# Will this change to a Trainium2 kernel pass its check?

The kernel runs 3 model parts in a row (siglip, confl, internlm) on the 8 cores of one Trainium2 chip. It is written with Tile and Bass and kept as a source tree under src/, which a build step joins into one file. The check builds it, runs it in the instruction-level simulator with the race detector on, and compares the outputs with a reference. The source before the change passes.

## The change

~~~diff
--- a/src/schedule.py
+++ b/src/schedule.py
@@ -17,43 +17,42 @@
     sg_attn.attention(e)
     sg_proj.residual_in(e)
     sg_ffn.prepare(e)
-    keep_warm(e, 6, 18)
+    keep_warm(e, 6, 4)
     e.stream.after(e.sg.mixr)
     cache.load_keys(e, range(0, 8))
     sg_proj.project(e)
     cf_load.vectors(e)
     il_load.vectors(e)
-    cf_load.rotary(e)
     e.stream.after(e.sg.hall1)
     cf_load.weights_qkv(e)
     cache.load_values(e, range(0, 2))
-    cache.load_keys(e, range(8, 10))
+    cache.load_keys(e, range(8, 11))
     cf_load.diagonals(e, range(0, 1))
-    keep_warm(e, 7, 1)
+    keep_warm(e, 7, 4)
     sg_ffn.up(e)
     cf_load.diagonals(e, range(1, 2))
     sg_ffn.down(e)
     cf_ffn.prepare(e, "f1", e.cf.f1up, 6)
-    keep_warm(e, 6, 5)
+    keep_warm(e, 7, 6)
     sg_ffn.total(e)
 def confl(e):
     cf_ffn.norm_first(e)
     cf_load.diagonals(e, range(2, 5))
-    cache.turn_keys(e, range(0, 5), by_act=True)
-    keep_warm(e, 5, 4)
+    cache.turn_keys(e, range(0, 4), by_act=True)
+    keep_warm(e, 5, 2)
     e.stream.after(e.cf.hall1)
     cf_load.weights_out(e)
     il_load.angles(e)
     cf_ffn.first(e)
     cf_qkv.prepare(e)
+    cf_load.rotary(e)
     cf_load.diagonals(e, range(5, 7))
-    cache.turn_keys(e, range(5, 8), by_act=True)
+    cache.turn_keys(e, range(4, 6), by_act=True)
     cf_ffn.total(e)
     cf_qkv.normed(e)
     cf_qkv.halo(e)
-    cache.turn_keys(e, range(8, 10), by_act=True)
+    cache.turn_keys(e, range(6, 11), by_act=True)
     cf_load.diagonals(e, range(7, 8))
-    keep_warm(e, 5, 4)
     e.stream.after(e.cf.hall1)
     cf_load.weights_pw1(e, 0)
     cf_load.weights_pw1(e, 1)
@@ -67,7 +66,7 @@
     sg_ffn.send(e)
     cf_proj.project(e)
     e.stream.after(e.cf.mixr)
-    cache.load_keys(e, range(10, 16))
+    cache.load_keys(e, range(11, 16))
     cf_load.weights_ffn2(e)
     sg_ffn.store(e)
     cf_qkv.release(e)
@@ -77,14 +76,14 @@
     conv.taps(e)
     conv.finish(e)
     cf_ffn.norm_second(e)
-    cache.turn_keys(e, range(10, 16))
+    cache.turn_keys(e, range(11, 16))
     il_qkv.merge(e, range(0, 5))
-    keep_warm(e, 5, 4)
+    keep_warm(e, 5, 2)
+    e.stream.after(e.cf.hall1)
+    cache.load_values(e, range(2, 3))
     last.ahead(e)
     il_qkv.merge(e, range(5, 8))
     last.ahead_down(e)
-    e.stream.after(e.cf.recvz)
-    cache.load_values(e, range(2, 3))
     last.others(e)
     last.norm_ahead(e)
     last.others_end(e)
~~~

## Review

The diff moves cf_load.rotary, shifts keys loads and turns, and waits hall1 instead of recvz before load_values. This look reads lines 1-80 of src/schedule.py to see the order around the hunks that fall there. Which calls stand between the old and the new place of cf_load.rotary, and between the loads and turns of keys?

~~~text
$ cat -n src/schedule.py | sed -n '1,80p'
1	from src.common import consts
2	from src.common.order import keep_warm
3	from src.confl import attn as cf_attn, conv, ffn as cf_ffn, last, load as cf_load, out as cf_out, proj as cf_proj, qkv as cf_qkv
4	from src.internlm import attn as il_attn, cache, load as il_load, out as il_out, qkv as il_qkv
5	from src.siglip import attn as sg_attn, ffn as sg_ffn, load as sg_load, proj as sg_proj, qkv as sg_qkv
6	def siglip(e):
7	    sg_load.first(e)
8	    e.pid_dve = e.nc.vector.partition_id()
9	    keep_warm(e, 5, 12)
10	    sg_qkv.head(e)
11	    e.pid_pool = e.nc.gpsimd.partition_id()
12	    sg_load.weights(e)
13	    cf_load.weights_ffn1(e)
14	    cf_load.rows(e)
15	    il_load.rows(e)
16	    consts.edges(e)
17	    sg_attn.attention(e)
18	    sg_proj.residual_in(e)
19	    sg_ffn.prepare(e)
20	    keep_warm(e, 6, 18)
21	    e.stream.after(e.sg.mixr)
22	    cache.load_keys(e, range(0, 8))
23	    sg_proj.project(e)
24	    cf_load.vectors(e)
25	    il_load.vectors(e)
26	    cf_load.rotary(e)
27	    e.stream.after(e.sg.hall1)
28	    cf_load.weights_qkv(e)
29	    cache.load_values(e, range(0, 2))
30	    cache.load_keys(e, range(8, 10))
31	    cf_load.diagonals(e, range(0, 1))
32	    keep_warm(e, 7, 1)
33	    sg_ffn.up(e)
34	    cf_load.diagonals(e, range(1, 2))
35	    sg_ffn.down(e)
36	    cf_ffn.prepare(e, "f1", e.cf.f1up, 6)
37	    keep_warm(e, 6, 5)
38	    sg_ffn.total(e)
39	def confl(e):
40	    cf_ffn.norm_first(e)
41	    cf_load.diagonals(e, range(2, 5))
42	    cache.turn_keys(e, range(0, 5), by_act=True)
43	    keep_warm(e, 5, 4)
44	    e.stream.after(e.cf.hall1)
45	    cf_load.weights_out(e)
46	    il_load.angles(e)
47	    cf_ffn.first(e)
48	    cf_qkv.prepare(e)
49	    cf_load.diagonals(e, range(5, 7))
50	    cache.turn_keys(e, range(5, 8), by_act=True)
51	    cf_ffn.total(e)
52	    cf_qkv.normed(e)
53	    cf_qkv.halo(e)
54	    cache.turn_keys(e, range(8, 10), by_act=True)
55	    cf_load.diagonals(e, range(7, 8))
56	    keep_warm(e, 5, 4)
57	    e.stream.after(e.cf.hall1)
58	    cf_load.weights_pw1(e, 0)
59	    cf_load.weights_pw1(e, 1)
60	    cf_load.weights_pw2(e)
61	    cf_qkv.qkv(e)
62	    arrived = cf_attn.attention(e)
63	    cf_proj.window(e)
64	    sg_ffn.turned(e)
65	    keep_warm(e, 5, 6)
66	    arrived(hold=True)
67	    sg_ffn.send(e)
68	    cf_proj.project(e)
69	    e.stream.after(e.cf.mixr)
70	    cache.load_keys(e, range(10, 16))
71	    cf_load.weights_ffn2(e)
72	    sg_ffn.store(e)
73	    cf_qkv.release(e)
74	    conv.gate(e)
75	    il_load.weights_qkv(e)
76	    cf_ffn.prepare(e, "f2", e.cf.f2up, 0)
77	    conv.taps(e)
78	    conv.finish(e)
79	    cf_ffn.norm_second(e)
80	    cache.turn_keys(e, range(10, 16))
~~~

Lines 26 and 48-49 show rotary moving from before the siglip hall1 wait to after cf_qkv.prepare; line 80 shows late turns. From the diff's names rotary, load_keys, load_values and turn_keys: where are they defined and which other lines of src/ name a rotary tile?

~~~text
$ grep -rnE 'def (rotary|load_keys|load_values|turn_keys|keep_warm|after|vectors|diagonals|angles|ahead|ahead_down)\b|rotary|\brot\b|\.(cos|sin)\b' src
src/schedule.py:26:    cf_load.rotary(e)
src/internlm/attn.py:12:    def after(op):
src/internlm/cache.py:3:def load_keys(e, chunks):
src/internlm/cache.py:7:def turn_keys(e, chunks, by_act=False):
src/internlm/cache.py:27:def load_values(e, chunks):
src/internlm/load.py:5:def vectors(e):
src/internlm/load.py:7:def angles(e):
src/internlm/load.py:9:    e.stream.whole(*[(t, e.ins["internlm_" + n][:, :].to_broadcast([128, 64])) for n, t in (("cos", s.cos), ("sin", s.sin))])
src/internlm/qkv.py:60:        for t, tab in ((s.t1, s.cos), (s.t2, s.sin)):
src/internlm/qkv.py:72:        done[dv.at()] = aps(s.qT, s.t2, s.cos, s.sin) + banks(e, 0, 3)
src/common/stream.py:21:    def after(self, tile):
src/common/order.py:34:def keep_warm(e, bank, n, ahead=()):
src/confl/last.py:22:def ahead(e):
src/confl/last.py:47:def ahead_down(e):
src/confl/load.py:14:def vectors(e):
src/confl/load.py:22:def rotary(e):
src/confl/load.py:25:    done = {(po, 2): aps(s.cst, s.rep), (pe, 2): aps(s.rep, e.c.ident_b) + banks(e, 6, 7), (dv, 2): aps(s.cos, s.sin) + banks(e, 6, 7)}
src/confl/load.py:27:        for n, dst in enumerate((s.cos, s.sin)):
src/confl/load.py:38:def diagonals(e, blocks):
src/confl/qkv.py:31:        (dv, 5): aps(s.k), (dv, 8): aps(s.q0), (dv, 9): aps(s.q1), (dv, 10): aps(s.rall, s.qraw, s.t1, s.t2, s.cos, s.sin) + banks(e, 3, 4, 5, 6, 7),
src/confl/qkv.py:54:            nc.vector.tensor_tensor(s.t1[:, i, :], s.qraw[:, i, :], s.cos[:], OP.mult).then_inc(dv, 1)
src/confl/qkv.py:56:            nc.vector.tensor_tensor(s.t2[:, i, :], A.f32(6 + n, 512), s.sin[:], OP.mult).then_inc(dv, 1)
src/siglip/norm_in.py:27:    def after(op):
~~~

The hits place rotary at src/confl/load.py:22 with banks 6 and 7 in its done table, and its tables s.cos and s.sin read at src/confl/qkv.py:54 and 56. From those hits this look opens load.py. Which instructions, engines, tiles and banks does rotary hold, and how do vectors and diagonals stand to it?

~~~text
$ cat -n src/confl/load.py | sed -n '1,62p'
1	from concourse import mybir
2	from src.common import consts
3	from src.common.order import aps, banks, sems
4	from src.common.stream import blocks
5	from src.confl.config import COL2, SCALE, TAPS, VEC, VEC2
6	OP = mybir.AluOpType
7	def rows(e):
8	    s, i = e.cf, e.ins
9	    e.stream.rows(s.rows, [(i["confl_" + n][:], 8, 128) for n in VEC])
10	    e.nc.gpsimd.memset(s.rows2[:], 0.0)
11	    e.stream.rows(s.rows2, [(i["confl_" + n][:], r, 128) for n, r in VEC2])
12	    e.stream.load(s.rows3, [(s.rows3[0:120, :], i["confl_taps"].rearrange("j (k p) -> (j k) p", p=128))])
13	    e.stream.load(s.cst, [(s.cst[:, n, :, :], i["confl_" + c].rearrange("(t p) f -> p t f", p=128)) for n, c in enumerate(("cos", "sin"))])
14	def vectors(e):
15	    nc, s = e.nc, e.cf
16	    consts.columns(e, 7, s.cols, s.rows, 128)
17	    consts.columns(e, 6, s.cols2, s.rows2, 34)
18	    consts.columns(e, 7, s.taps, s.rows3, 120)
19	    nc.vector.tensor_copy(s.b16[:], s.cols[:])
20	    b_q = s.cols2[:, COL2["b_q"] : COL2["b_q"] + 1]
21	    nc.vector.tensor_scalar(b_q, b_q, SCALE, None, op0=OP.mult)
22	def rotary(e):
23	    nc, s, A = e.nc, e.cf, e.A
24	    pe, dv, po = sems(e, "pe", "dv", "po")
25	    done = {(po, 2): aps(s.cst, s.rep), (pe, 2): aps(s.rep, e.c.ident_b) + banks(e, 6, 7), (dv, 2): aps(s.cos, s.sin) + banks(e, 6, 7)}
26	    with e.tc.tile_critical(done=done):
27	        for n, dst in enumerate((s.cos, s.sin)):
28	            for t in range(4):
29	                rep = s.rep[:, n, t, :].rearrange("p (q f) -> p q f", q=4)
30	                op = nc.gpsimd.tensor_copy(rep, s.cst[:, n, t, :].unsqueeze(1).to_broadcast([128, 4, 32]))
31	            op.then_inc(po, 1)
32	            nc.tensor.wait_ge(po, n + 1)
33	            for t in range(4):
34	                op = nc.tensor.transpose(A.bf(6 + n, 4, 128)[:, t, :], s.rep[:, n, t, :], e.c.ident_b[:])
35	            op.then_inc(pe, 1)
36	            nc.vector.wait_ge(pe, n + 1)
37	            nc.vector.tensor_copy(dst[:], A.bf(6 + n, 512)).then_inc(dv, 1)
38	def diagonals(e, blocks):
39	    nc, s, dv = e.nc, e.cf, e.sem["dv"]
40	    with e.tc.tile_critical(done={(dv, 1): aps(*[s.diag[k] for k in blocks], s.taps, e.c.ident_b)}):
41	        for k in blocks:
42	            for j in range(TAPS):
43	                op = nc.vector.tensor_scalar(s.diag[k][:, j, :], e.c.ident_b[:], s.taps[:, 8 * j + k : 8 * j + k + 1], None, op0=OP.mult)
44	        op.then_inc(dv, 1)
45	def weights_ffn1(e):
46	    s, i = e.cf, e.ins
47	    e.stream.whole((s.f1up, blocks(i["confl_w_f1up"])), (s.f1down, blocks(i["confl_w_f1down"])))
48	def weights_qkv(e):
49	    s, i = e.cf, e.ins
50	    e.stream.load(s.wqkv, [(s.wqkv[:, :, j * 128 : (j + 1) * 128], blocks(i["confl_w_" + n])) for j, n in enumerate("qkv")])
51	def weights_out(e):
52	    e.stream.whole((e.cf.wo, blocks(e.ins["confl_w_o"])))
53	def weights_pw1(e, half):
54	    w = (e.cf.pw1a, e.cf.pw1b)[half]
55	    e.stream.whole((w, blocks(e.ins["confl_w_pw1"])[:, 4 * half : 4 * half + 4, :]))
56	def weights_pw2(e):
57	    e.stream.whole((e.cf.pw2, blocks(e.ins["confl_w_pw2"])))
58	def weights_ffn2(e):
59	    s, i = e.cf, e.ins
60	    e.stream.whole((s.f2up, blocks(i["confl_w_f2up"])), (s.f2down, blocks(i["confl_w_f2down"])))
~~~

The grep that preceded shows load_keys at line 3, turn_keys at line 7 and load_values at line 27 of src/internlm/cache.py. From the diff's cache calls this look opens that file. Which tiles, banks and engines do the key loads and turns use, and does a chunk number select an offset, or a parity, that 4, 6 or 11 as a bound could upset?

~~~text
$ cat -n src/internlm/cache.py | sed -n '1,45p'
1	from src.common.order import aps, banks, sems
2	CHUNKS, RUN = 16, 8
3	def load_keys(e, chunks):
4	    past = e.ins["internlm_k_past"].rearrange("b o s e -> (b o s) e")
5	    for c in chunks:
6	        e.stream.whole((e.il.KT[c], past[c * 1024 : c * 1024 + 1024, :].rearrange("(p j) e -> p j e", j=RUN)))
7	def turn_keys(e, chunks, by_act=False):
8	    nc, A = e.nc, e.A
9	    pe, dv, ac = sems(e, "pe", "dv", "ac")
10	    for c in chunks:
11	        kt, bank = e.il.KT[c], 6 + c % 2
12	        on_act = by_act or c % 2
13	        who = ac if on_act else dv
14	        with e.tc.tile_critical(done={(pe, 1): aps(e.c.ident_b) + banks(e, bank), (who, 1): [kt[:], *banks(e, bank)]}):
15	            ps = A.bf(bank, 8, 128)
16	            for j in range(RUN):
17	                op = nc.tensor.transpose(ps[:, j, :], kt[:, j, :], e.c.ident_b[:])
18	            op.then_inc(pe, 1)
19	            dst = kt[:].rearrange("p b (j a) -> p j b a", j=RUN)
20	            src = ps.rearrange("p j (b a) -> p j b a", b=8)
21	            if on_act:
22	                nc.scalar.wait_ge(pe, 1)
23	                nc.scalar.copy(dst, src).then_inc(ac, 1)
24	            else:
25	                nc.vector.wait_ge(pe, 1)
26	                nc.vector.tensor_copy(dst, src).then_inc(dv, 1)
27	def load_values(e, chunks):
28	    past = e.ins["internlm_v_past"].rearrange("b o s e -> s (b o) e")
29	    e.stream.whole(*[(e.il.V[c], past[:, c * 32 : c * 32 + 32, :]) for c in chunks])
~~~

Lines 23-37 of load.py show rotary copying s.cst to s.rep on gpsimd, transposing into banks 6 and 7 and filling s.cos and s.sin on vector; line 13 loads s.cst early. cache.py line 11 puts turns on bank 6 or 7 by parity, no bound upsets that. Names cst, rep, cos, sin, KT and V: where is each placed and used?

~~~text
$ grep -rnE '\b(cst|rep)\b|"(cos|sin|KT|V|diag|hall1|recvz|t1|t2|KT.*|V.*)"|KT\[|\.V\[|\.hall1|\.recvz|prio=|place\(' src
src/schedule.py:27:    e.stream.after(e.sg.hall1)
src/schedule.py:44:    e.stream.after(e.cf.hall1)
src/schedule.py:57:    e.stream.after(e.cf.hall1)
src/schedule.py:86:    e.stream.after(e.cf.recvz)
src/internlm/attn.py:16:            op = nc.tensor.matmul(ps[:, :, b], lhsT=s.KT[b // 8][:, b % 8, :], rhs=s.qT[:, :, b], start=True, stop=True)
src/internlm/attn.py:56:            op = nc.tensor.matmul(ps[:, :, b], lhsT=s.V[b // 32][:, b % 32, :], rhs=s.PT[:, :, b], start=False, stop=True, skip_group_check=True)
src/internlm/plan.py:6:    "cos": (CONST + 1824, [128, 64], BF),
src/internlm/plan.py:7:    "sin": (CONST + 1952, [128, 64], BF),
src/internlm/plan.py:10:    **{f"KT{c}": (KT + 2048 * c, [128, 8, 128], BF) for c in range(16)},
src/internlm/plan.py:11:    **{f"V{c}": (W_A + 8192 * c, [128, 32, 128], BF) for c in range(4)},
src/internlm/plan.py:17:    "t1": (OLD + 5632, [128, 3, 128], F32),
src/internlm/plan.py:18:    "t2": (OLD + 7168, [128, 3, 128], F32),
src/internlm/cache.py:6:        e.stream.whole((e.il.KT[c], past[c * 1024 : c * 1024 + 1024, :].rearrange("(p j) e -> p j e", j=RUN)))
src/internlm/cache.py:11:        kt, bank = e.il.KT[c], 6 + c % 2
src/internlm/cache.py:29:    e.stream.whole(*[(e.il.V[c], past[:, c * 32 : c * 32 + 32, :]) for c in chunks])
src/internlm/load.py:9:    e.stream.whole(*[(t, e.ins["internlm_" + n][:, :].to_broadcast([128, 64])) for n, t in (("cos", s.cos), ("sin", s.sin))])
src/common/arena.py:23:    def place(self, name, shape, dtype, offset):
src/common/arena.py:29:        return Placed({k: self.place(prefix + k, s, d, o) for k, (o, s, d) in plan.items()})
src/confl/last.py:37:        done[pe.at()] = aps(s.f2up, s.hall0, s.hall1) + banks(e, 0, 1, 2, 3, 4, 7)
src/confl/last.py:77:    e.X.scatter(s.recvz[:], s.sendz[:])
src/confl/last.py:126:        done[pe.at()] = aps(s.f2up, s.f2down, s.hall1, *s.hid) + banks(e, 0, 1, 2, 3, 5, 6, 7)
src/confl/last.py:141:            op = nc.tensor.matmul(A.f32(4, 128), lhsT=c.ident_b[:], rhs=s.recvz[:, r, :], start=r == 0, stop=r == 7)
src/confl/last.py:145:        done[pe.at()] = aps(s.recvz)
src/confl/plan.py:7:    "cst": (MID + 8960, [128, 2, 4, 32], BF),
src/confl/plan.py:8:    "rep": (MID + 9472, [128, 2, 4, 128], BF),
src/confl/plan.py:13:    "cos": (CONST + 3584, [128, 512], BF),
src/confl/plan.py:14:    "sin": (CONST + 4608, [128, 512], BF),
src/confl/plan.py:32:    "hall1": (ACT + 13312, [128, 8, 4 * W], BF),
src/confl/plan.py:45:    "t1": (ACT + 31744, [128, 2, 512], BF),
src/confl/plan.py:46:    "t2": (ACT + 36864, [128, 2, 512], BF),
src/confl/plan.py:68:    "recvz": (W_B + 2048, [128, 8, 128], BF),
src/confl/plan.py:84:ARRIVALS = ("mixr", "hall0", "hall1", "rall", "recv0", "recv1", "recv2", "recvx", "recvz", "halo", "zall", "yall")
src/confl/load.py:13:    e.stream.load(s.cst, [(s.cst[:, n, :, :], i["confl_" + c].rearrange("(t p) f -> p t f", p=128)) for n, c in enumerate(("cos", "sin"))])
src/confl/load.py:25:    done = {(po, 2): aps(s.cst, s.rep), (pe, 2): aps(s.rep, e.c.ident_b) + banks(e, 6, 7), (dv, 2): aps(s.cos, s.sin) + banks(e, 6, 7)}
src/confl/load.py:29:                rep = s.rep[:, n, t, :].rearrange("p (q f) -> p q f", q=4)
src/confl/load.py:30:                op = nc.gpsimd.tensor_copy(rep, s.cst[:, n, t, :].unsqueeze(1).to_broadcast([128, 4, 32]))
src/confl/load.py:34:                op = nc.tensor.transpose(A.bf(6 + n, 4, 128)[:, t, :], s.rep[:, n, t, :], e.c.ident_b[:])
src/confl/qkv.py:30:        (pe, 5): aps(s.wqkv, s.hall0, s.hall1, e.c.rotT, s.qraw) + banks(e, 3, 4, 5, 6, 7), (pe, 6): aps(e.c.ones_b) + banks(e, 2), (ac, 3): aps(s.qraw, s.vT, s.cols2) + banks(e, 3, 4, 5),
src/confl/qkv.py:63:    e.X.grant("hall", e.cf.hall0, e.cf.hall1, e.cf.rall)
src/build.py:20:    return SRC.parent / (module.replace(".", "/") + ".py")
(47 lines in all)
~~~

The hits put cst at MID + 8960 and rep at MID + 9472 (src/confl/plan.py:7-8), while cos and sin lie in CONST. Rotary now runs later, perhaps after a tile that reuses these bytes of MID, so this look, from those hits, opens the plan. Which tiles written before the new place of rotary overlap bytes MID + 8960 to MID + 11520, and what are diag and recvz beside?

~~~text
$ cat -n src/confl/plan.py | sed -n '1,80p'
1	from src.common.arena import ACT, BF, CONST, F32, MID, W_A, W_B, W_C
2	from src.confl.config import K, W, WW
3	PLAN = {
4	    "rows": (MID + 8448, [128, 128], BF),
5	    "rows2": (CONST + 768, [128, 128], BF),
6	    "rows3": (MID + 8704, [128, 128], BF),
7	    "cst": (MID + 8960, [128, 2, 4, 32], BF),
8	    "rep": (MID + 9472, [128, 2, 4, 128], BF),
9	    "cols": (CONST + 2432, [128, 128], F32),
10	    "cols2": (CONST + 2944, [128, 36], F32),
11	    "b16": (CONST + 5664, [128, 128], BF),
12	    "taps": (CONST + 3104, [128, 120], F32),
13	    "cos": (CONST + 3584, [128, 512], BF),
14	    "sin": (CONST + 4608, [128, 512], BF),
15	    "f1up": (W_B, [128, K, 512], BF),
16	    "f1down": (W_B + 8192, [128, 4, 1024], BF),
17	    "wqkv": (W_C, [128, K, 384], BF),
18	    "wo": (W_C + 6144, [128, K, 1024], BF),
19	    "pw1a": (W_A + 16384, [128, 4, 2048], BF),
20	    "pw1b": (W_A + 32768, [128, 4, 2048], BF),
21	    "pw2": (W_B, [128, K, 1024], BF),
22	    "f2up": (W_C, [128, K, 512], BF),
23	    "f2down": (W_C + 8192, [128, 4, 1024], BF),
24	    **{f"diag{k}": (MID + 3840 * k, [128, 15, 128], BF) for k in range(8)},
25	    "xf": (ACT, [128, K, W], F32),
26	    "xb": (ACT + 2048, [128, K, W], F32),
27	    "cen": (ACT + 4096, [128, K, WW], F32),
28	    "sq": (ACT + 6592, [128, K, WW], BF),
29	    "h0": (ACT + 7840, [128, 4, W], BF),
30	    "h1": (ACT + 8352, [128, 4, W], BF),
31	    "hall0": (ACT + 9216, [128, 8, 4 * W], BF),
32	    "hall1": (ACT + 13312, [128, 8, 4 * W], BF),
33	    **{f"hid{m}": (ACT + 22528 + 1024 * m, [128, 512], BF) for m in range(4)},
34	    "rall": (ACT + 18432, [128, 8, W], F32),
35	    "xm": (ACT + 50432, [128, K, W], BF),
36	    "cb": (ACT + 51456, [128, K, W], BF),
37	    **{f"send{i}": (ACT + 27648 + 3072 * i, [128, 8, 192 if i < 2 else 128], BF) for i in range(3)},
38	    **{f"recv{i}": (ACT + 36864 + 3072 * i, [128, 8, 192 if i < 2 else 128], BF) for i in range(3)},
39	    "hs": (ACT + 20480, [128, K, 14], F32),
40	    "halo": (ACT + 22528, [128, 10, K, 14], F32),
41	    "qraw": (ACT + 27648, [128, 2, 512], BF),
42	    "k": (ACT + 29696, [128, 512], BF),
43	    "q0": (ACT + 30720, [128, 512], BF),
44	    "q1": (ACT + 48416, [128, 512], BF),
45	    "t1": (ACT + 31744, [128, 2, 512], BF),
46	    "t2": (ACT + 36864, [128, 2, 512], BF),
47	    "v": (ACT + 40960, [128, 4, 2, 65], BF),
48	    "P": (ACT + 9216, [128, 5, 512], BF),
49	    "small": (ACT + 20928, [128, 64], F32),
50	    "PT": (ACT + 31744, [128, 2, 4, 526], BF),
51	    "mixs": (ACT + 42016, [78, 8, 128], BF),
52	    "vT": (ACT + 44064, [128, 512], BF),
53	    "mixr": (ACT + 45088, [78, 8, 128], BF),
54	    "mixT": (ACT + 21184, [128, K, WW], BF),
55	    "xw": (ACT + 31744, [128, K, WW], F32),
56	    "xa": (ACT + 34240, [128, K, WW], F32),
57	    "sig": (ACT + 36736, [128, K, WW], F32),
58	    "u": (ACT + 39232, [128, K, WW], BF),
59	    "cv": (ACT + 27648, [128, K, W], F32),
60	    "hn0": (ACT + 29696, [128, 4, W], BF),
61	    "hn1": (ACT + 30208, [128, 4, W], BF),
62	    "us": (ACT + 40480, [128, K, W], BF),
63	    "xaw": (ACT + 22528, [128, K, WW], BF),
64	    "cbw": (ACT + 23776, [128, K, WW], BF),
65	    "hw0": (ACT + 25024, [128, 4, WW], BF),
66	    "hw1": (ACT + 25664, [128, 4, WW], BF),
67	    "recvx": (W_B, [128, 8, 64], F32),
68	    "recvz": (W_B + 2048, [128, 8, 128], BF),
69	    "xs": (MID + 2048, [128, 8, 64], F32),
70	    "sendz": (MID + 4096, [128, 8, 128], BF),
71	    **{f"hidz{m}": (MID + 6144 + 256 * m, [128, 128], BF) for m in range(4)},
72	    "xz": (MID + 7168, [128, K, 16], F32),
73	    "cenz": (MID + 7680, [128, K, 16], F32),
74	    "cgz": (MID + 29696, [128, K, 16], F32),
75	    "sqz": (MID + 30208, [128, K, 16], BF),
76	    "yz": (MID + 30464, [128, K, 16], BF),
77	    "xmz": (ACT + 46080, [128, K, 16], BF),
78	    "xbz": (ACT + 46336, [128, K, 16], F32),
79	    "yT": (ACT + 25600, [128, K, W], BF),
80	    "yn": (ACT + 48224, [128, 512], BF),
~~~

The grep of placements showed offsets only by region names such as MID, CONST, ACT, KT, W_A and W_B, and gave no values for them. From those names: what base does each region carry in src/, and which tiles of the siglip and internlm plans are placed on MID or on KT, where the moved loads and rotary could meet them?

~~~text
$ grep -rnE '\b(MID|KT|W_A|W_B|CONST|OLD|ACT)\b *(=|,|\+)' src
src/internlm/attn.py:22:        done[pe.at()] = aps(*s.KT, s.qT, s.st, c.ident_f) + banks(e, 1, 2)
src/internlm/plan.py:1:from src.common.arena import BF, CONST, F32, KT, MID, W_A, W_B, W_C
src/internlm/plan.py:2:OLD = W_A + 32768
src/internlm/plan.py:4:    "rows": (MID + 11520, [128, 128], BF),
src/internlm/plan.py:5:    "cols": (CONST + 5952, [128, 16], F32),
src/internlm/plan.py:6:    "cos": (CONST + 1824, [128, 64], BF),
src/internlm/plan.py:7:    "sin": (CONST + 1952, [128, 64], BF),
src/internlm/plan.py:8:    "wqkv": (OLD, [128, 16, 512], BF),
src/internlm/plan.py:10:    **{f"KT{c}": (KT + 2048 * c, [128, 8, 128], BF) for c in range(16)},
src/internlm/plan.py:11:    **{f"V{c}": (W_A + 8192 * c, [128, 32, 128], BF) for c in range(4)},
src/internlm/plan.py:12:    "z": (MID + 2048, [128, 8, 128], BF),
src/internlm/plan.py:13:    "sq": (MID + 4096, [128, 8, 128], BF),
src/internlm/plan.py:14:    "rowsz": (MID + 6144, [128, 1024], BF),
src/internlm/plan.py:15:    "mall": (OLD, [128, 8, 256], BF),
src/internlm/plan.py:16:    "qr": (OLD + 4096, [128, 3, 128], F32),
src/internlm/plan.py:17:    "t1": (OLD + 5632, [128, 3, 128], F32),
src/internlm/plan.py:18:    "t2": (OLD + 7168, [128, 3, 128], F32),
src/internlm/plan.py:19:    "small": (OLD + 8704, [128, 128], F32),
src/internlm/plan.py:20:    "vb": (OLD + 9216, [128, 128], BF),
src/internlm/plan.py:21:    "qT": (OLD + 9472, [128, 2, 128], BF),
src/internlm/plan.py:22:    "st": (OLD + 9984, [128, 2, 128], F32),
src/internlm/plan.py:23:    "pf": (OLD + 11008, [128, 2, 128], F32),
src/internlm/plan.py:24:    "pb": (OLD + 12032, [128, 2, 128], BF),
src/internlm/plan.py:25:    "PT": (OLD + 12544, [128, 2, 128], BF),
src/internlm/plan.py:26:    "pdiag": (OLD + 13056, [128, 2, 128], BF),
src/internlm/plan.py:27:    "mixT": (OLD + 13568, [128, 256], BF),
src/internlm/plan.py:28:    "y2": (OLD + 14080, [128, 256], BF),
src/internlm/plan.py:29:    "yall": (W_B + 4096, [128, 8, 256], BF),
src/internlm/plan.py:30:    **{f"w{k}": (W_B + 8192 + 1024 * k, [128, 512], BF) for k in range(8)},
src/internlm/plan.py:31:    "tmp": (MID + 25600, [128, 2, 512], F32),
src/common/arena.py:6:CONST = 0
src/common/arena.py:7:W_A = 6144
src/common/arena.py:8:W_B = 55872
src/common/arena.py:10:KT = 96832
src/common/arena.py:11:MID = 129600
src/common/arena.py:12:ACT = 160320
src/common/consts.py:6:    "ident_b": (CONST + 0, [128, 128], BF),
src/common/consts.py:7:    "ident_f": (CONST + 256, [128, 128], F32),
src/common/consts.py:8:    "ones_f": (CONST + 768, [128, 128], F32),
src/common/consts.py:9:    "ones_b": (CONST + 1280, [128, 128], BF),
(160 lines in all)
~~~

plan.py line 24 puts diag2 at MID + 7680, length 15*128*2 = 3840, thus to MID + 11520, over cst (MID + 8960) and rep (MID + 9472 to 11520); schedule.py line 41 builds diag2 ahead of rotary's new place. From arena.place: is that overlap ordered by release, tracked by address, or flagged?

~~~text
$ cat -n src/common/arena.py | sed -n '1,70p'
1	from concourse import mybir
2	BF, F32 = mybir.dt.bfloat16, mybir.dt.float32
3	SIZE = {BF: 2, F32: 4}
4	BASE = 16512
5	TOTAL = 212_800
6	CONST = 0
7	W_A = 6144
8	W_B = 55872
9	W_C = 72256
10	KT = 96832
11	MID = 129600
12	ACT = 160320
13	def nbytes(shape, dtype):
14	    n = SIZE[dtype]
15	    for d in shape[1:]:
16	        n *= d
17	    return n
18	class Arena:
19	    def __init__(self, nc):
20	        self.nc, self.placed = nc, {}
21	        self.slab = nc.alloc_sbuf_tensor("slab", [128, TOTAL + 32], mybir.dt.uint8)
22	        self.bank = [nc.alloc_psum_tensor(f"bank{i}", [128, 512], F32) for i in range(8)]
23	    def place(self, name, shape, dtype, offset):
24	        end = offset + nbytes(shape, dtype)
25	        assert offset % 32 == 0 and end <= TOTAL, (name, offset, end)
26	        self.placed[name] = (offset, end)
27	        return self.nc.alloc_sbuf_tensor_at(name, list(shape), dtype, offset=BASE + offset)
28	    def place_all(self, plan, prefix=""):
29	        return Placed({k: self.place(prefix + k, s, d, o) for k, (o, s, d) in plan.items()})
30	    def f32(self, b, *shape):
31	        return view(self.bank[b][:], shape)
32	    def bf(self, b, *shape):
33	        return view(self.bank[b][:].bitcast(BF), shape)
34	class Placed:
35	    def __init__(self, tensors):
36	        self.__dict__.update(tensors)
37	        for k, t in tensors.items():
38	            if k[-1].isdigit() and k.rstrip("0123456789") + "0" in tensors:
39	                self.__dict__.setdefault(k.rstrip("0123456789"), []).append(t)
40	def view(ap, shape):
41	    n = 1
42	    for d in shape:
43	        n *= d
44	    ap = ap[:, 0:n]
45	    if len(shape) == 1:
46	        return ap
47	    names = "abcd"[: len(shape)]
48	    return ap.rearrange(f"p ({' '.join(names)}) -> p {' '.join(names)}", **dict(zip(names, shape)))
~~~

The grep of bases gave MID = 129600 and KT = 96832, and src/confl/plan.py places cst, rep and diag2 on MID. tile_critical with its done table wraps rotary and diagonals; load.py imports aps, banks and sems from src/common/order.py, and schedule.py imports keep_warm from there. From those imports: what do aps and banks hand to done, and which engine and bank does keep_warm use?

~~~text
$ cat -n src/common/order.py | sed -n '1,60p'
1	from concourse import mybir
2	AF = mybir.ActivationFunctionType
3	SEMS = {
4	    "pe": "PE", "ss": "PE scores", "tt": "PE turned", "pv": "PE mixes", "fp": "PE fill",
5	    "dv": "DVE", "mx": "DVE maxima", "ev": "DVE evacuations", "mo": "DVE mixes",
6	    "ac": "ACT", "pp": "ACT exponentials", "ea": "ACT evacuations", "fe": "ACT fill",
7	    "po": "Pool",
8	}
9	def allocate(tc):
10	    return {n: tc.alloc_semaphore(n) for n in SEMS}
11	def sems(e, *names):
12	    return [e.sem[n] for n in names]
13	class Count:
14	    def __init__(self, sem):
15	        self.sem, self.n = sem, 0
16	    def __call__(self, op):
17	        op.then_inc(self.sem, 1)
18	        self.n += 1
19	        return self.n
20	    def at(self, n=None):
21	        return (self.sem, self.n if n is None else n)
22	    def behind(self, engine):
23	        engine.wait_ge(self.sem, self.n)
24	        return self(engine.nop())
25	def counts(e, *names):
26	    return [Count(e.sem[n]) for n in names]
27	def table(e, func):
28	    return e.nc.scalar.activation(e.c.scrap[:, 1:2], e.c.scrap[:, 0:1], func)
29	def busy(e, bank, n):
30	    ones = e.c.ones_b
31	    for _ in range(n):
32	        op = e.nc.tensor.matmul(e.A.f32(bank, 512), lhsT=ones[:], rhs=ones[:, 0:1].to_broadcast([128, 512]), start=True, stop=True)
33	    return op
34	def keep_warm(e, bank, n, ahead=()):
35	    pe = e.sem["pe"]
36	    with e.tc.tile_critical(done={(pe, 1): [e.c.ones_b[:], *aps(*ahead), *banks(e, bank)]}):
37	        for w in ahead:
38	            op = e.nc.tensor.matmul(e.A.f32(bank, 512), lhsT=e.c.ones_b[:], rhs=w[:], start=True, stop=True)
39	        if n:
40	            op = busy(e, bank, n)
41	        op.then_inc(pe, 1)
42	def aps(*tensors):
43	    return [t[:] for t in tensors]
44	def banks(e, *numbers):
45	    return [e.A.bank[b][:] for b in numbers]
~~~

arena.py line 27 places tiles by fixed offset with no release in those lines, so diag2 over cst is not refused there; order.py shows keep_warm writes its bank with matmuls on nc.tensor. From alloc_sbuf_tensor_at: does the library track which tensor last wrote a byte and report reads of bytes overwritten through another one?

~~~text
$ grep -rnE 'stale|uninit|unwritten|overwritten|clobber|last_writer|another tensor|def alloc_sbuf_tensor_at|belongs to' lib/concourse
(library or docs, not printed)
~~~

An earlier grep gave KT = 96832, so KT10, newly loaded at the first hunk, starts 20480 bytes into that region. sg_ffn.turned, send and store come later, at lines 64, 67 and 72 of schedule.py. From the siglip calls in the diff: which siglip tiles lie on KT or MID, and which banks do the sg_ffn steps name?

~~~text
$ grep -rnE '\((KT|MID)( \+|,)|banks\(|"hall1"|A\.(f32|bf)\(' src/siglip
src/siglip/norm_in.py:37:            op = nc.tensor.transpose(A.bf(k // 2, 2, 4, 128)[:, k % 2, t, :], xn[:, t, :, k], e.c.ident_b[:])
src/siglip/attn.py:15:            nc.scalar.activation(s.k1[0:DH, :], A.f32(4, 512)[0:DH], AF.Identity, bias=s.cols[0:DH, 71:72]).then_inc(self.sem, 1)
src/siglip/attn.py:18:            nc.scalar.copy(s.v[:, 2 * (i - 1) : 2 * i, :, 0:DH], A.f32(4 + i, 2, 2, DH)).then_inc(self.sem, 2)
src/siglip/attn.py:20:            ps = A.f32(4, 512)[0:DH]
src/siglip/attn.py:26:            ps = A.f32(4 + i, 2, 2, DH)
src/siglip/attn.py:48:        "fill": {(fill.pe, 3): aps(s.wqkv, s.hT) + banks(e, 4, 5, 6), (fill.sem, 5): aps(s.k1, s.v, s.cols) + banks(e, 4, 5, 6)},
src/siglip/plan.py:4:    "rows": (KT + 27648, [128, 128], BF),
src/siglip/plan.py:11:    **{f"xin{t}": (KT + 2304 * t, [128, 1152], BF) for t in range(4)},
src/siglip/plan.py:12:    "xn": (KT + 9216, [128, 4, 1152], BF),
src/siglip/plan.py:13:    "hT": (KT + 18432, [128, K, 512], BF),
src/siglip/plan.py:16:    "P": (KT + 9216, [128, 5, 512], BF),
src/siglip/plan.py:31:    "hall1": (ACT + 13312, [128, 8, 5 * W], BF),
src/siglip/plan.py:42:ARRIVALS = ("mixr", "hall0", "hall1", "rall", "recv0", "recv1", "recv2", "yall")
src/siglip/qkv.py:18:        rows = pe(nc.tensor.transpose(A.bf(7, 72), s.rows[0:72, :], c.ident_b[0:72, 0:72]))
src/siglip/qkv.py:21:            src, g, b = A.bf(k // 2, 2, 512)[:, k % 2, :], s.ga[:, 0, k : k + 1], s.ga[:, 1, k : k + 1]
src/siglip/qkv.py:25:                listed(ac, *banks(e, k // 2))
src/siglip/qkv.py:29:                listed(dv, *banks(e, k // 2))
src/siglip/qkv.py:31:        listed(ac, *aps(s.ga, s.xn, s.hT), *banks(e, 5))
src/siglip/qkv.py:33:        nc.vector.wait_ge(dv.sem, dv(nc.vector.tensor_copy(s.cols[:, 0:72], A.bf(7, 72))))
src/siglip/qkv.py:35:        listed(dv, *aps(s.cols), *banks(e, 6))
src/siglip/qkv.py:37:            return nc.tensor.matmul(A.f32(bank, 512)[0:DH], lhsT=s.wqkv[:, j, k, h * DH : (h + 1) * DH], rhs=s.hT[:, k, :], start=k == ORDER[0], stop=k == ORDER[-1])
src/siglip/qkv.py:42:        listed(pe, *aps(s.wqkv, s.hT, s.xn, s.rows, c.ident_b, c.ones_b), *banks(e, 0, 1, 2, 3, 4, 5, 6))
src/siglip/qkv.py:47:        listed(pe, *banks(e, 7))
src/siglip/qkv.py:49:        dv(nc.vector.tensor_scalar(s.k0[0:DH, :], A.f32(6, 512)[0:DH], s.cols[0:DH, 70:71], None, op0=OP.add))
src/siglip/qkv.py:55:            ac(nc.scalar.activation(out[0:DH, :], A.f32(bank, 512)[0:DH], AF.Identity, bias=s.cols[0:DH, 68 + i : 69 + i], scale=SCALE))
src/siglip/qkv.py:57:        listed(ac, *banks(e, 7))
~~~

The lib hits showed an uninitialised-read option, lib/concourse/timeline_sim.py:176, with no sign of byte ownership. src/siglip/plan.py places hT at KT + 18432, so KT10 starts 2048 bytes into it; KT9 (KT + 18432) already starts at its first byte. From that option: does the simulator also object when a tensor's bytes were written through another tensor?

~~~text
$ grep -rnE '[Uu]ninitialized.*(raise|error|Error|read|mask)|raise .*([Rr]ead|[Oo]verlap)|(written|reused|claimed|owned) (by|through|as) (a |an |another |the )?(other|different|tensor|later)|other tensor|different tensor' lib/concourse
(library or docs, not printed)
~~~

The last result led to lib/concourse/bass_interp_rust.pyi:461-463, on check_uninitialized_reads: at its default True a read raises if it meets unwritten bytes or bytes whose last writer was another tensor; the comment there has it switched off where a run does not test its data values. Cst thus lies under diag2 when rotary reads it. The stream's after, the bank use of the sg_ffn steps and the order of accesses around V2 were not read and stay open. How does the changed kernel end in the check?

## Verdict

1. The change moves cf_load.rotary from line 26 of src/schedule.py to after cf_qkv.prepare, that is behind cf_load.diagonals(e, range(2, 5)) at line 41. It also shifts key loads and turns and a value load, and changes keep_warm calls.
2. src/confl/plan.py:24 places diag2 at MID + 3840*2 = MID + 7680, with 15*128*2 = 3840 bytes, to MID + 11520. Cst is at MID + 8960 (line 7) and rep at MID + 9472 (line 8), both inside it. In the old order rotary had read both before diag2 was built.
3. Now src/confl/load.py:43 writes diag2 on vector first, and load.py:30 then reads s.cst on gpsimd. Cst's first byte is 1280 bytes into diag2, at tap 1280/256 = 5. No second load of cst appeared in the grep. arena.py:27 places by fixed offset, so nothing seen there refuses it.
4. lib/concourse/bass_interp_rust.pyi:461-463 says that, with check_uninitialized_reads at its default True, a read of bytes last written through another tensor raises. The comment there has it switched off where a run does not test its data values; this check compares values. This should fire on cst before wrong values reach the comparison. Rep would also spoil diag2.
5. KT10 overlaps siglip hT, as KT9 did; its ordering was not opened. Turns keep bank 6 + c % 2 (cache.py:11). Open: the stream wait before V2, keep_warm on bank 7 before sg_ffn.total, and rotary's banks 6 and 7. These weigh less than step 4.

Forecast: bad read.

## The check

~~~text
tile_stack_siglip_confl_internlm.py: 37 modules, 1966 lines
E   concourse.bass_interp.WorkerFailure: Worker process crashed during simulation: 1 (exit code 1), 4 (exit code 1), 5 (exit code 1), 6 (exit code 1), 7 (exit code 1), 8 (exit code 1)
E   Worker 1 raised RuntimeError: Attempt to read data for sbuf tensor timed_kernel/cf_cst_158 (id: 71) accessed memory that's potentially conflicting with
E     - timed_kernel/cf_diag2_177 (debug: Some(OpDebugInfo(OpDebugInfoData { op_name: None, tensorizer_id: None, filename: Some("tile_stack_siglip_confl_internlm.py"), lineno: Some(30), bass_funcname: Some("common_arena__Arena.place"), kernel_name: Some("test_tile_stack_siglip_confl_internlm:timed_kernel"), 
E    [len(self.mem_ids) = 216]
E   caused by RuntimeError: in instruction I-1904: OpDebugInfo(OpDebugInfoData { op_name: None, tensorizer_id: None, filename: Some("tile_stack_siglip_confl_internlm.py"), lineno: Some(1173), bass_funcname: Some("confl_load__rotary"), kernel_name: Some("test_tile_stack_siglip_confl_internlm:timed_kernel"), 
E   (The other workers' errors are in this exception's `raised`, and on stderr.)
1 failed
~~~

## Finding the cause

The check answered the verdict's question: it fails in rotary, reading cf_cst while cf_diag2 conflicts. The changed source must be seen to place a cure. From the diff's hunks in src/schedule.py: which calls stand between diagonals(2, 5), cf_qkv.prepare and rotary, and after them until the end?

~~~text
$ cat -n src/schedule.py | sed -n '24,103p'
24	    cf_load.vectors(e)
25	    il_load.vectors(e)
26	    e.stream.after(e.sg.hall1)
27	    cf_load.weights_qkv(e)
28	    cache.load_values(e, range(0, 2))
29	    cache.load_keys(e, range(8, 11))
30	    cf_load.diagonals(e, range(0, 1))
31	    keep_warm(e, 7, 4)
32	    sg_ffn.up(e)
33	    cf_load.diagonals(e, range(1, 2))
34	    sg_ffn.down(e)
35	    cf_ffn.prepare(e, "f1", e.cf.f1up, 6)
36	    keep_warm(e, 7, 6)
37	    sg_ffn.total(e)
38	def confl(e):
39	    cf_ffn.norm_first(e)
40	    cf_load.diagonals(e, range(2, 5))
41	    cache.turn_keys(e, range(0, 4), by_act=True)
42	    keep_warm(e, 5, 2)
43	    e.stream.after(e.cf.hall1)
44	    cf_load.weights_out(e)
45	    il_load.angles(e)
46	    cf_ffn.first(e)
47	    cf_qkv.prepare(e)
48	    cf_load.rotary(e)
49	    cf_load.diagonals(e, range(5, 7))
50	    cache.turn_keys(e, range(4, 6), by_act=True)
51	    cf_ffn.total(e)
52	    cf_qkv.normed(e)
53	    cf_qkv.halo(e)
54	    cache.turn_keys(e, range(6, 11), by_act=True)
55	    cf_load.diagonals(e, range(7, 8))
56	    e.stream.after(e.cf.hall1)
57	    cf_load.weights_pw1(e, 0)
58	    cf_load.weights_pw1(e, 1)
59	    cf_load.weights_pw2(e)
60	    cf_qkv.qkv(e)
61	    arrived = cf_attn.attention(e)
62	    cf_proj.window(e)
63	    sg_ffn.turned(e)
64	    keep_warm(e, 5, 6)
65	    arrived(hold=True)
66	    sg_ffn.send(e)
67	    cf_proj.project(e)
68	    e.stream.after(e.cf.mixr)
69	    cache.load_keys(e, range(11, 16))
70	    cf_load.weights_ffn2(e)
71	    sg_ffn.store(e)
72	    cf_qkv.release(e)
73	    conv.gate(e)
74	    il_load.weights_qkv(e)
75	    cf_ffn.prepare(e, "f2", e.cf.f2up, 0)
76	    conv.taps(e)
77	    conv.finish(e)
78	    cf_ffn.norm_second(e)
79	    cache.turn_keys(e, range(11, 16))
80	    il_qkv.merge(e, range(0, 5))
81	    keep_warm(e, 5, 2)
82	    e.stream.after(e.cf.hall1)
83	    cache.load_values(e, range(2, 3))
84	    last.ahead(e)
85	    il_qkv.merge(e, range(5, 8))
86	    last.ahead_down(e)
87	    last.others(e)
88	    last.norm_ahead(e)
89	    last.others_end(e)
90	    e.stream.after(e.cf.recv2)
91	    cache.load_values(e, range(3, 4))
92	    il_load.weights_out(e)
93	    keep_warm(e, 7, 0, e.il.w)
94	def internlm(e):
95	    il_qkv.qkv(e)
96	    il_attn.scores(e, lambda: last.sums(e))
97	    il_attn.mix(e, last.Norm)
98	    keep_warm(e, 2, 8)
99	    cf_out.turned(e)
100	    cf_out.send(e)
101	    il_out.rows(e)
102	    il_out.store_rows(e)
103	    cf_out.store(e)
~~~

Lines 40, 47 and 48 of src/schedule.py show diag2 built ahead of rotary, with turns next at line 50 on banks 6 and 7. From the diff's sg_ffn and cf_ffn calls: which file defines prepare, up, down and total, and which banks do their lines name?

~~~text
$ grep -rnE 'def (prepare|up|down|total|first|norm_first|normed|turned)\b|(f32|bf)\([67]|banks\(e, [^)]*[67]|bank' src
src/internlm/attn.py:2:from src.common.order import aps, banks, counts, table
src/internlm/attn.py:22:        done[pe.at()] = aps(*s.KT, s.qT, s.st, c.ident_f) + banks(e, 1, 2)
src/internlm/attn.py:35:        done[ac.at()] = aps(s.pf, s.small) + banks(e, 2)
src/internlm/attn.py:48:        done[dv.at()] = aps(s.st, s.pf, s.pdiag, c.ident_f, s.small) + banks(e, 1, 2)
src/internlm/attn.py:65:        done[dv.at()] = aps(s.PT) + banks(e, 3)
src/internlm/attn.py:70:        done[pe.at()] = aps(s.pb, s.vb, s.pdiag, s.PT, *s.V, c.ident_b) + banks(e, 0, 3)
src/internlm/attn.py:77:            done[count.at()] = used + (banks(e, 0) if count is ac else [])
src/internlm/cache.py:1:from src.common.order import aps, banks, sems
src/internlm/cache.py:11:        kt, bank = e.il.KT[c], 6 + c % 2
src/internlm/cache.py:14:        with e.tc.tile_critical(done={(pe, 1): aps(e.c.ident_b) + banks(e, bank), (who, 1): [kt[:], *banks(e, bank)]}):
src/internlm/cache.py:15:            ps = A.bf(bank, 8, 128)
src/internlm/qkv.py:2:from src.common.order import aps, banks, counts, sems, table
src/internlm/qkv.py:31:        def part(bank, a, b, ks):
src/internlm/qkv.py:33:                op = nc.tensor.matmul(A.f32(bank, b - a), lhsT=s.z[:, k, :], rhs=s.w[k][:, a:b], start=k == 0, stop=k == 7)
src/internlm/qkv.py:49:        done[pe.at()] = aps(s.z, s.sq, *s.w, c.ones_b) + banks(e, 0, 1, 2)
src/internlm/qkv.py:53:        done[ac.at()] = aps(s.z, s.sq, s.vb, c.eps, s.small) + banks(e, 1, 2)
src/internlm/qkv.py:70:        done[pe.at()] = aps(s.qr, c.ident_f) + banks(e, 3)
src/internlm/qkv.py:72:        done[dv.at()] = aps(s.qT, s.t2, s.cos, s.sin) + banks(e, 0, 3)
src/internlm/out.py:2:from src.common.order import aps, banks, sems
src/internlm/out.py:7:    ps = e.A.bf(7, 8, 128)
src/internlm/out.py:8:    with e.tc.tile_critical(done={(pe, 1): aps(s.z, e.c.ident_b) + banks(e, 7), (ac, 1): aps(s.rowsz) + banks(e, 7)}):
src/internlm/out.py:20:    with e.tc.tile_critical(done={(pe, 1): aps(s.mall, s.wo) + banks(e, 1), (dv, 1): aps(s.y2, s.rowsz) + banks(e, 1)}):
src/common/proj.py:2:from src.common.order import aps, banks, counts, sems, table
src/common/proj.py:4:def project(e, K, W, w, xb, out, copy, bank, used, recv=None, bias=None, src=None):
src/common/proj.py:12:        (pe, n): aps(w, *used["src"], *([c.ident_b] if n0 else [])) + banks(e, *bank),
src/common/proj.py:13:        (dv, nd - 1): aps(*used["copy"]), (dv, nd): aps(*(used["src"][1:] if n0 else []), *used["x"], *used["cols"], *used["out"]) + banks(e, *bank),
src/common/proj.py:20:                ps = A.bf(bank[i], b - a, W)
src/common/proj.py:30:                ps = A.f32(bank[n0 + g], size, W)
src/common/proj.py:42:def turn(nc, c, A, src, K, W, bias, out, bank):
src/common/proj.py:45:        ps = A.bf(bank + k0 // 8, n, W)
src/common/proj.py:49:def back(e, src, K, W, out, bank, used):
src/common/proj.py:56:            ps = A.bf(bank[half], len(blocks), 128)[0:W]
src/common/proj.py:63:            done[count.at()] = aps(used["out"]) + banks(e, bank[half])
src/common/proj.py:64:        done[pe.at()] = aps(used["src"], c.ident_b) + banks(e, *bank)
src/common/norm.py:2:from src.common.order import aps, banks, busy, sems, table
src/common/norm.py:8:def ln_columns(e, x, xm, K, W, gain, bias, eps, outs, t, bank, used, after, spare=None, dve_only=False):
src/common/norm.py:14:    mean, var = A.f32(bank[0], W), A.f32(bank[1], W)
src/common/norm.py:19:        (pe, 1): aps(c.ones_b, *used["x"]) + banks(e, bank[0]),
src/common/norm.py:20:        (pe, 2): aps(t.sq, c.ones_b) + banks(e, bank[1]),
src/common/norm.py:21:        (dv, 2): aps(*used["x"]) + banks(e, bank[0]),
(171 lines in all)
~~~

Those 40 lines, cut from 171, did not reach the sg_ffn and cf_ffn definitions. They come from the files schedule.py imports; the two ffn modules most likely call a shared file. From the diff's cf_ffn.prepare: which bank numbers do the lines of src/confl/ffn.py name?

~~~text
$ grep -rnE 'def |bank|f32\(|bf\(|ffn\.|import' src/confl/ffn.py
1:from concourse import mybir
2:from src.common import ffn as f
3:from src.common import fold, norm
4:from src.confl.config import COL, COL2, FF, K, W
6:def vec(s, name, n=8):
8:def prepare(e, n, up, bank):
12:    fold.fold(e, up, K, [(0, FF, bias, 1.0, bias)], vec(s, "g_" + n), s.b16[:, c : c + 8], bank, {"b16": s.b16, "cols": [s.cols, s.cols2]})
13:def normed(e, n, x, xm, src):
20:def total(e):
23:def norm_first(e):
26:def first(e):
30:def norm_second(e):
~~~

The cut list named no line of either ffn module, so keep_warm(e, 7, 6) ahead of sg_ffn.total in the changed schedule is not yet settled. From that call: which bank numbers do the lines of src/siglip/ffn.py name for up, down and total, and is bank 7 among those alive there?

~~~text
$ grep -rnE 'def |bank|f32\(|bf\(|ffn\.|import' src/siglip/ffn.py
1:from concourse import mybir
2:from src.common import ffn as f
3:from src.common import fold, proj
4:from src.siglip.config import FF, K, W
6:def prepare(e):
11:def up(e):
14:def down(e):
17:def total(e):
21:def turned(e):
24:def send(e):
26:def store(e):
~~~

Those lines show cf_ffn.prepare folding through src/common/fold.py with a bank argument, 6 for f1, and both ffn modules importing src/common/ffn.py as f; no bank number of up, down or total showed. From those hits: which banks does the shared file take for up, down and total?

~~~text
$ cat -n src/common/ffn.py | sed -n '1,75p'
1	from concourse import mybir
2	from src.common.order import aps, banks, sems, table
3	OP, AF = mybir.AluOpType, mybir.ActivationFunctionType
4	def tiles(n):
5	    return [(a, min(128, n - a)) for a in range(0, n, 128)]
6	def up(e, halls, rs, K, w, width, bias, func, hid, used):
7	    nc, A = e.nc, e.A
8	    pe, dv, ac = sems(e, "pe", "dv", "ac")
9	    ms, cut = tiles(width), K // 2
10	    done = {
11	        (pe, len(ms)): aps(w, *halls) + banks(e, *range(len(ms))), (dv, len(ms)): aps(rs) + banks(e, *range(len(ms))),
12	        (ac, len(ms)): aps(*used) + banks(e, *range(len(ms))),
13	    }
14	    for m, t in enumerate(hid):
15	        done[(ac, m + 1)] = [*done.get((ac, m + 1), []), t[:]]
16	    with e.tc.tile_critical(done=done):
17	        for i, (a, b) in enumerate(((0, cut), (cut, K))):
18	            for m, (f, n) in enumerate(ms):
19	                ps = A.f32(m, 8, 64)[0:n]
20	                for k in range(a, b):
21	                    rhs = halls[i][:, :, (k - a) * 64 : (k - a + 1) * 64]
22	                    op = nc.tensor.matmul(ps, lhsT=w[:, k, f : f + n], rhs=rhs, start=k == 0, stop=k == K - 1)
23	                if i:
24	                    op.then_inc(pe, 1)
25	                    nc.vector.wait_ge(pe, m + 1)
26	                    nc.vector.tensor_tensor(ps, ps, rs[0:n], OP.mult).then_inc(dv, 1)
27	                    nc.scalar.wait_ge(dv, m + 1)
28	                    nc.scalar.activation(hid[m][0:n, :], A.f32(m, 512)[0:n], func, bias=bias[0:n, m : m + 1]).then_inc(ac, 1)
29	    e.X.grant("hall", *halls, rs)
30	def down(e, hid, width, w, send, recv):
31	    nc, A = e.nc, e.A
32	    pe, dv, ac = sems(e, "pe", "dv", "ac")
33	    ks, m = tiles(width), 0
34	    for i, piece in enumerate(send):
35	        n = piece.shape[2] // 64
36	        bank = [(0 if i % 2 else 5) + j for j in range(n)]
37	        done = {
38	            (pe, n): aps(w, *hid) + banks(e, *bank),
39	            (dv, (n + 1) // 2): aps(piece), (ac, n // 2): aps(piece),
40	            (dv, (n + 1) // 2 + 1): banks(e, *bank[0::2]), (ac, n // 2 + 1): banks(e, *bank[1::2]),
41	        }
42	        with e.tc.tile_critical(done=done):
43	            for j in range(n):
44	                for k, (_, rows) in enumerate(ks):
45	                    op = nc.tensor.matmul(A.f32(bank[j], 512), lhsT=w[0:rows, k, m * 128 : (m + 1) * 128], rhs=hid[k][0:rows, :], start=k == 0, stop=k == len(ks) - 1)
46	                op.then_inc(pe, 1)
47	                dst, src = piece[:, :, j * 64 : (j + 1) * 64], A.f32(bank[j], 8, 64)
48	                if j % 2:
49	                    nc.scalar.wait_ge(pe, j + 1)
50	                    nc.scalar.copy(dst, src).then_inc(ac, 1)
51	                else:
52	                    nc.vector.wait_ge(pe, j + 1)
53	                    nc.vector.tensor_copy(dst, src).then_inc(dv, 1)
54	                m += 1
55	            for engine, sem, last in ((nc.vector, dv, (n + 1) // 2), (nc.scalar, ac, n // 2)):
56	                engine.wait_ge(sem, last)
57	                engine.nop().then_inc(sem, 1)
58	        e.X.claim(f"recv{i}")
59	        e.X.scatter(recv[i][:], piece[:])
60	def total(e, recv, scale, xb, outs, used):
61	    nc, c, A = e.nc, e.c, e.A
62	    pe, dv, ac = sems(e, "pe", "dv", "ac")
63	    bank, n = [3, 4, 0][: len(recv)], len(recv)
64	    done = {(pe, n): aps(c.ident_b, *recv) + banks(e, *bank), (dv, len(outs) * n): aps(*outs[1:], *used) + banks(e, *bank), (ac, 1): aps(c.scrap)}
65	    done.setdefault((dv, len(outs) * (n - 1) + 1), []).extend(aps(outs[0]))
66	    with e.tc.tile_critical(done=done):
67	        table(e, AF.Sqrt).then_inc(ac, 1)
68	        m = 0
69	        for i, piece in enumerate(recv):
70	            size = piece.shape[2] // 64
71	            for r in range(8):
72	                op = nc.tensor.matmul(A.f32(bank[i], size * 64), lhsT=c.ident_b[:], rhs=piece[:, r, :], start=r == 0, stop=r == 7)
73	            op.then_inc(pe, 1)
74	            nc.vector.wait_ge(pe, i + 1)
75	            for o in outs:
~~~

Lines 63-64 give total banks 3, 4 and 0 and list them in its done table, so keep_warm on bank 7 misses them. What the diff's e.stream.after(e.cf.hall1) does ahead of load_values stays unread; the earlier grep pointed to src/common/stream.py:21. From that hit: what does after make the stream wait for?

~~~text
$ cat -n src/common/stream.py | sed -n '1,60p'
1	RINGS = {"sync": 16, "scalar": 2, "gpsimd": 2}
2	class Stream:
3	    def __init__(self, tc):
4	        self.tc, self.turn = tc, dict.fromkeys(RINGS, 0)
5	        self.ring = {q: [tc.alloc_semaphore(f"load_{q}{i}") for i in range(n)] for q, n in RINGS.items()}
6	    def load(self, tile, parts, queue="sync"):
7	        sem = self.ring[queue][self.turn[queue] % RINGS[queue]]
8	        self.turn[queue] += 1
9	        with self.tc.tile_critical(done={(sem, 16 * len(parts)): [tile[:]]}):
10	            for out, src in parts:
11	                getattr(self.tc.nc, queue).dma_start(out=out, in_=src).then_inc(sem, 16)
12	    def whole(self, *items, queue="sync"):
13	        for tile, src in items:
14	            self.load(tile, [(tile[:], src)], queue)
15	    def rows(self, rows, parts):
16	        at, items = 0, []
17	        for vec, n, w in parts:
18	            items.append((rows[at : at + n, 0:w], vec.rearrange("(a b) -> a b", b=w)))
19	            at += n
20	        self.load(rows, items)
21	    def after(self, tile):
22	        sync = self.tc.nc.sync
23	        sync.keepalive_nop([sync.lower_ap(tile[:])])
24	def blocks(ap):
25	    return ap.rearrange("(k p) f -> p k f", p=128)
~~~

Lines 21-23 show that after puts a sync nop that names the tile; loads go to the sync queue too by default (lines 6 and 12). The cure may delay diag2 until rotary is done, at lines 48-49 of src/schedule.py. From the diff's diagonals: which lines of src/ read or write a diag tile, and could any of them run before line 49?

~~~text
$ grep -rnE '\bdiag\b|\bdiag[{0-9]|diagonals' src
src/schedule.py:30:    cf_load.diagonals(e, range(0, 1))
src/schedule.py:33:    cf_load.diagonals(e, range(1, 2))
src/schedule.py:40:    cf_load.diagonals(e, range(2, 5))
src/schedule.py:49:    cf_load.diagonals(e, range(5, 7))
src/schedule.py:55:    cf_load.diagonals(e, range(7, 8))
src/confl/plan.py:24:    **{f"diag{k}": (MID + 3840 * k, [128, 15, 128], BF) for k in range(8)},
src/confl/conv.py:47:        (pe, 2): aps(*s.diag, s.u) + banks(e, 6, 7), (ac, 1): aps(e.c.scrap), (ac, 3): aps(s.xm) + banks(e, 6, 7), (dv, 2): aps(s.cv) + banks(e, 6, 7),
src/confl/conv.py:55:                    op = nc.tensor.matmul(ps[:, k - 4 * g, :], lhsT=s.diag[k][:, j, :], rhs=s.u[:, k, j : j + W], start=j == 0, stop=j == TAPS - 1)
src/confl/load.py:38:def diagonals(e, blocks):
src/confl/load.py:40:    with e.tc.tile_critical(done={(dv, 1): aps(*[s.diag[k] for k in blocks], s.taps, e.c.ident_b)}):
src/confl/load.py:43:                op = nc.vector.tensor_scalar(s.diag[k][:, j, :], e.c.ident_b[:], s.taps[:, 8 * j + k : 8 * j + k + 1], None, op0=OP.mult)
~~~

Apart from the placement at src/confl/plan.py:24 and the code of diagonals, the result showed diag tiles only at src/confl/conv.py:47 and 55, and conv.taps comes at line 76 of src/schedule.py, so block 2 can be built after rotary at line 48. The patch leaves rotary where the change put it and moves diag2 to the next group. Does the kernel then pass?

The message names cf_cst, read in confl_load__rotary, as conflicting with cf_diag2. In src/confl/plan.py, diag2 spans MID + 7680 to MID + 11520 (7680 + 15*128*2), and cst at MID + 8960 (line 7) and rep at MID + 9472 (line 8) lie inside it. The change moved cf_load.rotary to line 48 of src/schedule.py, behind cf_load.diagonals(e, range(2, 5)) at line 40. The vector engine therefore overwrites cst with diag2 (src/confl/load.py:43) before gpsimd copies cst to rep (load.py:30), and the read meets bytes last written through another tensor. Building block 2 after rotary restores the order, and diag2 is first read by conv.taps at line 76.

~~~diff
--- a/src/schedule.py
+++ b/src/schedule.py
@@ -37,7 +37,7 @@
     sg_ffn.total(e)
 def confl(e):
     cf_ffn.norm_first(e)
-    cf_load.diagonals(e, range(2, 5))
+    cf_load.diagonals(e, range(3, 5))
     cache.turn_keys(e, range(0, 4), by_act=True)
     keep_warm(e, 5, 2)
     e.stream.after(e.cf.hall1)
@@ -46,7 +46,7 @@
     cf_ffn.first(e)
     cf_qkv.prepare(e)
     cf_load.rotary(e)
-    cf_load.diagonals(e, range(5, 7))
+    cf_load.diagonals(e, (2, 5, 6))
     cache.turn_keys(e, range(4, 6), by_act=True)
     cf_ffn.total(e)
     cf_qkv.normed(e)
~~~

The read of cf_cst should find its own bytes, since diag2 is written after rotary has read cst and rep. The kernel likely passes with outputs that agree with the reference. The waits before V2 and the bank order around rotary, read only in part, are the remaining doubt.

~~~text
tile_stack_siglip_confl_internlm.py: 37 modules, 1966 lines
Relative error of output 0 in the simulator: 3.684e-03
Relative error of output 1 in the simulator: 5.353e-03
Relative error of output 2 in the simulator: 6.357e-03
1 passed
~~~

The fix was run again with one part left out at a time (lines of the changed kernel):
- src/schedule.py:40: needed; without it: E   concourse.bass_interp.WorkerFailure: Worker process crashed during simulation: 1 (exit code 1), 2 (exit code 1), 3 (exit code 1), 5 (exit code 1), 6 (exit code 1), 8 (exit code 1)
- src/schedule.py:49: needed; without it: E   concourse.bass_interp.WorkerFailure: Worker process crashed during simulation: 1 (exit code 1), 2 (exit code 1), 3 (exit code 1), 4 (exit code 1), 5 (exit code 1), 6 (exit code 1), 7 (exit code 1)

## Why

In src/confl/plan.py, diag2 spans MID + 7680 to MID + 11520, and cst (MID + 8960) and rep (MID + 9472) lie inside that range. The change put cf_load.rotary behind cf_load.diagonals(e, range(2, 5)), which writes diag2. Worker 1 stopped in confl_load__rotary: its read of cf_cst met memory potentially conflicting with cf_diag2. With rotary left in its new place and block 2 built by the call after it, the kernel passed. Leaving out either edit failed: without line 40 block 2 is again built before rotary, and without line 49 no call builds it; the printed crash lists name no read.

In these runs the kernel held where rotary came before the diagonals call that builds diag2, and failed where diag2, which shares bytes with cst, was built first.

Read before the verdict: src/schedule.py:1-80, src/confl/load.py:1-62, src/internlm/cache.py:1-45, src/confl/plan.py:1-80, src/common/arena.py:1-70, src/common/order.py:1-60.
